# Will this change to a Trainium2 kernel pass its check?

The kernel runs 3 model parts in a row (gptneo, yuan, nllbd) on the 8 cores of one Trainium2 chip. It is written with Tile and Bass and kept as a source tree under src/, which a build step joins into one file. The check builds it, runs it in the instruction-level simulator with the race detector on, and compares the outputs with a reference. The source before the change passes.

## The change

~~~diff
--- a/src/common/arena.py
+++ b/src/common/arena.py
@@ -36,7 +36,8 @@
     )),
     (E, 8192, (*((f"turn{i}", [128, 256], F32) for i in (1, 2, 3, 4)),)),
     (E, 8192, (
-        ("p0", [128, 128, 8], BF16), ("p1", [128, 128, 8], BF16), ("pd0", [128, 8, 128], BF16), ("pd1", [128, 8, 128], BF16),
+        ("p0", [128, 128], F32), ("p1", [128, 128], F32), ("pn", [128, 256], BF16), ("pt", [128, 256], BF16),
+        ("pd", [128, 8, 256], BF16),
     )),
     (E, 8192, (("y1_all", [128, 8, 256], BF16),)),
     (E + 8192, 16384, (("spread", [128, 8, 1024], BF16),)),
@@ -53,8 +54,7 @@
         ("w_o", [128, 16, 256], BF16), ("cos", [128, 128], F32), ("sin", [128, 64], F32),
         ("ms", [128, 1], F32), ("rs", [128, 1], F32), ("q16", [128, 256], BF16), ("v16", [128, 256], BF16),
         ("s_new", [128, 2], F32), ("p_new", [128, 2], F32), ("shift", [128, 2], F32), ("sum", [128, 2], F32), ("tot", [128, 2], F32),
-        ("of8", [128, 8], F32), ("mask", [128, 128], F32), ("inv0", [128, 128], BF16), ("inv1", [128, 128], BF16),
-        ("diag0", [128, 128], BF16), ("diag1", [128, 128], BF16),
+        ("own8", [128, 8], F32), ("rsq", [128, 1], F32), ("diag0", [128, 128], BF16), ("diag1", [128, 128], BF16),
         ("mixt", [128, 256], BF16), ("mixes", [128, 8, 256], BF16), ("y1", [128, 256], BF16),
         ("gb3f", [128, 6, 8], F32), ("own3", [7, 128], BF16), ("wide3", [2, 1024], BF16), ("up3", [4, 128], BF16),
     )),
--- a/src/common/consts.py
+++ b/src/common/consts.py
@@ -11,18 +11,15 @@
     k.pool.memset(at["mhalf"][:, :], -0.5).then_inc(boot, 1)
     k.pool.memset(at["ones"][:, :], 1.0).then_inc(boot, 1)
     k.pool.wait_ge(boot, 4)
-    k.pool.tensor_copy(at["perm"][:, :].rearrange("p (j g i) -> p j g i", j=4, i=2), at["ident"][:, :].rearrange("p (g j i) -> p j g i", j=4, i=2)).then_inc(boot, 1)
-    k.pool.tensor_copy(at["unperm"][:, :].rearrange("p (g j i) -> p g j i", j=4, i=2), at["ident"][:, :].rearrange("p (j g i) -> p g j i", j=4, i=2)).then_inc(boot, 1)
+    k.pool.tensor_copy(at["perm"][:, :].rearrange("p (f g) -> p f g", f=4), at["ident"][:, :].rearrange("p (g f) -> p f g", f=4)).then_inc(boot, 1)
+    k.pool.tensor_copy(at["unperm"][:, :].rearrange("p (g f) -> p g f", f=4), at["ident"][:, :].rearrange("p (f g) -> p g f", f=4)).then_inc(boot, 1)
 def later(k):
-    at, mask = k.at, k.sem["mask"]
+    at = k.at
     k.dve.memset(at["spread"][:, :, :], 0.0).then_inc(k.sem["spread"], 1)
     k.dve.wait_ge(k.sem["boot"], BOOT)
     k.dve.tensor_reduce(
-        at["of8"][:, :], at["ident"][:, :].rearrange("q (p f) -> q f p", f=8), axis=k.x_axis, op=OP.add
-    ).then_inc(mask, 1)
-    k.dve.wait_ge(mask, 1)
-    of8 = at["of8"][:, :].rearrange("p (j i) -> p j i", i=2).unsqueeze(2).broadcast_to([128, 4, 16, 2])
-    k.dve.tensor_copy(at["mask"][:, :].rearrange("p (j g i) -> p j g i", j=4, i=2), of8).then_inc(mask, 1)
+        at["own8"][:, :], at["ident"][:, :].rearrange("q (c p) -> q c p", c=8), axis=k.x_axis, op=OP.add
+    ).then_inc(k.sem["mask"], 1)
 def causal(k, neg):
     mask = k.at["causal"]
     k.pool.memset(mask[:, :], 0.0).then_inc(k.sem["causal"], 1)
--- a/src/common/names.py
+++ b/src/common/names.py
@@ -9,7 +9,7 @@
     "sum_pe", "sum_act", "sum_dve",
     "got_parts", "got_y0t", "got_y0",
     "kt_pe", "kt_act", "kt_dve", "rms", "qkv_pe", "qkv_act", "rot_dve", "qt_pe", "spread",
-    "sc_pe", "pt_pe", "soft_dve0", "soft_act0", "soft_dve1", "soft_act1", "pv_pe", "mix_act", "w_o", "o_pe", "o_act",
+    "sc_pe", "soft_dve", "soft_act", "pv_pe", "mix_act", "w_o", "o_pe", "o_act",
     "got_mix", "got_y1",
     "small3", "pick", "causal", "mem_pe", "mem_act", "mem_dve", "ln", "ln_pe", "ln_act", "ln_dve", "proj_pe", "proj_act", "proj_dve",
     "at_pe", "at_dve", "at_act", "mix3", "merge_pe", "merge", "mlp_pe", "mlp_act", "mlp_dve", "own3", "fin_pe", "fin_dve",
--- a/src/nllbd/memory.py
+++ b/src/nllbd/memory.py
@@ -6,15 +6,14 @@
     for i in range(config.MEM_LOADS, config.MEM_LOADS + 5):
         k.pe.wait_ge(sem[f"ring{i % RING}"], LOAD * (i // RING + 1))
     k.pe.wait_ge(sem["pick"], 1)
-    k.pe.wait_ge(sem["soft_act0"], 2)
-    k.pe.wait_ge(sem["soft_act1"], 2)
-    k.pe.wait_ge(sem["soft_dve0"], 8)
+    k.pe.wait_ge(sem["kt_act"], 16)
+    k.pe.wait_ge(sem["kt_dve"], 16)
     for a in range(3):
         if a == 2:
             k.pe.wait_ge(sem["mem_act"], 1)
-        pe.transposes(k, a % 2, [at["mem"][:, a, t::8] for t in range(8)]).then_inc(sem["mem_pe"], 1)
+        pe.transposes(k, 4 + a % 2, [at["mem"][:, a, t::8] for t in range(8)]).then_inc(sem["mem_pe"], 1)
         out = at["memt"][:, :, a * 128 : a * 128 + 128]
-        tile = k.bank16(a % 2).rearrange("p (t n) -> p t n", t=8)
+        tile = k.bank16(4 + a % 2).rearrange("p (t n) -> p t n", t=8)
         if a % 2:
             k.dve.wait_ge(sem["mem_pe"], a + 1)
             k.dve.tensor_copy(out, tile).then_inc(sem["mem_dve"], 1)
@@ -24,7 +23,7 @@
     k.pe.wait_ge(sem["mem_act"], 2)
     k.pe.wait_ge(sem["mem_dve"], 1)
     everything = slice(0, 128)
-    keys = k.bank[4][:, 0:384]
+    keys = k.bank[6][:, 0:384]
     pe.chain(k, keys, [(at["w_ck"][:, t, :], at["memt"][:, t, :]) for t in range(8)], stop=False, skip_group_check=True)
     for a in range(3):
         row = bias.along_partitions(k, at["own3"], 4, everything)
@@ -33,10 +32,10 @@
     for a in range(3):
         pairs = [(at["memt"][:, t, a * 128 : a * 128 + 128], at["w_cv"][:, t, :]) for t in range(8)]
         pairs.append(bias.along_columns(k, at["own3"], 5, everything))
-        mm = pe.chain(k, k.bank[5][:, a * 128 : a * 128 + 128], pairs)
+        mm = pe.chain(k, k.bank[7][:, a * 128 : a * 128 + 128], pairs)
     mm.then_inc(sem["mem_pe"], 1)
     k.act.wait_ge(sem["mem_pe"], 4)
     k.act.activation(at["kct"][:, :], keys, ACT.Copy).then_inc(sem["mem_act"], 1)
     k.dve.wait_ge(sem["mem_pe"], 5)
-    k.dve.tensor_copy(at["vc"][:, :], k.bank[5][:, 0:384]).then_inc(sem["mem_dve"], 1)
+    k.dve.tensor_copy(at["vc"][:, :], k.bank[7][:, 0:384]).then_inc(sem["mem_dve"], 1)
 
--- a/src/schedule.py
+++ b/src/schedule.py
@@ -10,9 +10,8 @@
 from src.yuan import load as yuan_load
 def store(k):
     flat = [k.at[f"y{i}_all"][:, :, :].rearrange("p a c -> p (a c)") for i in range(3)]
-    rows = k.outs[0][:, :].rearrange("(g j i) c -> j g i c", j=4, i=2)
-    for j in range(4):
-        k.act.dma_start(rows[j, :, :, :], flat[0][32 * j : 32 * j + 32, :])
+    for f in range(4):
+        k.act.dma_start(k.outs[0][f::4, :], flat[0][32 * f : 32 * f + 32, :])
     k.sp.dma_start(k.outs[2][:, :], flat[2])
     k.sp.dma_start(k.outs[1][:, :], flat[1])
 def gptneo_layer(k):
@@ -42,12 +41,9 @@
             keys.emit(k, n)
         if n >= 2:
             scores.emit(k, n - 2)
-        if n == 20:
-            soft.emit(k, 0)
-    soft.emit(k, 1)
+    soft.emit(k)
     memory.emit(k)
-    for h in range(2):
-        values.emit(k, h)
+    values.emit(k)
     output.emit(k)
 def nllbd_layer(k):
     at, sem = k.at, k.sem
--- a/src/yuan/keys.py
+++ b/src/yuan/keys.py
@@ -2,13 +2,14 @@
 from src.common.names import ACT, LOAD, RING
 from src.yuan import config
 def emit(k, n):
-    at, sem, i = k.at, k.sem, config.KEY_LOADS + n
+    at, sem, i, bank = k.at, k.sem, config.KEY_LOADS + n, 4 + n % 4
     k.pe.wait_ge(sem[f"ring{i % RING}"], LOAD * (i // RING + 1))
-    k.pe.wait_ge(sem["kt_dve" if n % 2 else "kt_act"], n // 2)
+    if n >= 4:
+        k.pe.wait_ge(sem["kt_dve" if n % 2 else "kt_act"], n // 2 - 1)
     tiles = [at["kv"][:, n, r * 128 : r * 128 + 128] for r in range(8)]
-    pe.transposes(k, 6 + n % 2, tiles).then_inc(sem["kt_pe"], 1)
-    out = at["kt"][:, n, :].rearrange("p (f r c) -> p f r c", f=8, r=8)
-    tile = k.bank16(6 + n % 2).rearrange("p (r c f) -> p f r c", f=8, r=8)
+    pe.transposes(k, bank, tiles).then_inc(sem["kt_pe"], 1)
+    out = at["kt"][:, n, :].rearrange("p (c r s) -> p c r s", c=8, r=8)
+    tile = k.bank16(bank).rearrange("p (r c s) -> p c r s", c=8, r=8)
     if n % 2:
         k.dve.wait_ge(sem["kt_pe"], n + 1)
         k.dve.tensor_copy(out, tile).then_inc(sem["kt_dve"], 1)
--- a/src/yuan/load.py
+++ b/src/yuan/load.py
@@ -1,6 +1,5 @@
-def block(past, n):
-    head = past[:, n // 16, :, :].rearrange("(g f) (p r) e -> g p f (r e)", f=8, r=8)
-    return head[n % 16, :, :, :]
+def blocks(past):
+    return past[:, :, :, :].rearrange("(g f) h (p r) e -> g (f h p) (r e)", f=4, r=8)
 def projections(k):
     out = []
     for c, n in enumerate("qkv"):
@@ -8,11 +7,11 @@
         out += [(k.at["w_qkv"][:, c, r : r + 2, :], src[:, r : r + 2, :], None) for r in (0, 2, 4, 6)]
     return out
 def keys(k):
-    past = k.ins["yuan_k_past"][:, :, :, :]
-    return [(k.at["kv"][:, n, :], block(past, n), None if n else ("got_y0t", 16)) for n in range(32)]
+    past = blocks(k.ins["yuan_k_past"])
+    return [(k.at["kv"][:, n, :], past[n, :, :], None if n else ("got_y0t", 16)) for n in range(32)]
 def values(k):
-    past = k.ins["yuan_v_past"][:, :, :, :]
-    return [(k.at["kv"][:, n, :], block(past, n), ("kt_pe", n + 1)) for n in range(32)]
+    past = blocks(k.ins["yuan_v_past"])
+    return [(k.at["kv"][:, n, :], past[n, :, :], ("kt_pe", n + 1)) for n in range(32)]
 def small(k):
     cos, sin = k.ins["yuan_cos"][0:1, :], k.ins["yuan_sin"][0:1, :]
     return [(k.at["turns"][:, 64 * i : 64 * i + 64], src) for i, src in enumerate((cos, cos, sin))]
--- a/src/yuan/output.py
+++ b/src/yuan/output.py
@@ -2,11 +2,11 @@
 from src.common.names import ACT
 def emit(k):
     at, sem = k.at, k.sem
-    k.pool.wait_ge(sem["mix_act"], 2)
+    k.pool.wait_ge(sem["mix_act"], 1)
     exchange.gather(k, at["mixes"][:, :, :], at["mixt"][:, :], "got_mix")
     k.pe.wait_ge(sem["w_o"], 16 * 4)
     k.pe.wait_ge(sem["qkv_act"], 1)
-    acc = k.bank[0][:, 0:256]
+    acc = k.bank[3][:, 0:256]
     k.pe.matmul(acc, at["unperm"][:, :], at["y0"][:, :], start=True, stop=False)
     k.pe.wait_ge(sem["got_mix"], exchange.ALL)
     for t in range(16):
--- a/src/yuan/project.py
+++ b/src/yuan/project.py
@@ -11,6 +11,8 @@
     ).then_inc(sem["rms"], 1)
     k.pool.wait_ge(sem["rms"], 2)
     k.pool.tensor_tensor(at["rs"][:, :], at["ms"][:, :], at["mhalf"][:, :], OP.pow).then_inc(sem["rms"], 1)
+    k.dve.wait_ge(sem["rms"], 3)
+    k.dve.tensor_scalar(at["rsq"][:, :], at["rs"][:, :], config.SCALE, None, op0=OP.mult).then_inc(sem["rms"], 1)
     k.pe.wait_ge(sem["got_y0t"], exchange.ALL)
     for t in range(16):
         xt = at["msgs0"][:, t // 2, t % 2 * 64 : t % 2 * 64 + 64].bitcast(BF16)
--- a/src/yuan/rotate.py
+++ b/src/yuan/rotate.py
@@ -1,11 +1,10 @@
 from src.common.names import OP
 SPREAD, SCORE = 9, 13
-def products(k, bank, t1, t2):
+def products(k, bank, rs, t1, t2):
     at, d = k.at, k.sem["rot_dve"]
     x = bank[:, 0:256].rearrange("p (h t e) -> p h t e", h=2, t=2)
     cos = at["cos"][:, :].unsqueeze(1).broadcast_to([128, 2, 128])
     sin = at["sin"][:, :].unsqueeze(1).broadcast_to([128, 2, 64])
-    rs = at["rs"][:, 0:1]
     k.dve.scalar_tensor_tensor(t1, bank[:, 0:256].rearrange("p (h e) -> p h e", h=2), rs, cos, OP.mult, OP.mult).then_inc(d, 1)
     k.dve.scalar_tensor_tensor(t2[:, :, 0, :], x[:, :, 1, :], rs, sin, OP.mult, OP.mult).then_inc(d, 1)
     k.dve.scalar_tensor_tensor(t2[:, :, 1, :], x[:, :, 0, :], rs, sin, OP.mult, OP.mult).then_inc(d, 1)
@@ -17,9 +16,9 @@
     at, sem, d = k.at, k.sem, k.sem["rot_dve"]
     split = lambda name: at[name][:, :].rearrange("p (h t e) -> p h t e", h=2, t=2)
     k.dve.wait_ge(sem["vec_dve"], 3)
-    k.dve.wait_ge(sem["rms"], 3)
+    k.dve.wait_ge(sem["rms"], 4)
     k.dve.wait_ge(sem["qkv_pe"], 1)
-    products(k, k.bank[3], at["turn1"][:, :].rearrange("p (h e) -> p h e", h=2), split("turn2"))
+    products(k, k.bank[3], at["rsq"][:, 0:1], at["turn1"][:, :].rearrange("p (h e) -> p h e", h=2), split("turn2"))
     k.dve.wait_ge(d, 3)
     halves(k, split("q16"), split("turn1"), split("turn2"))
     k.pe.wait_ge(d, 5)
@@ -28,7 +27,7 @@
             k.bank16(2)[:, h * 128 : h * 128 + 128], at["q16"][:, h * 128 : h * 128 + 128], at["ident"][:, :]
         ).then_inc(sem["qt_pe"], 1)
     k.dve.wait_ge(sem["qkv_pe"], 2)
-    products(k, k.bank[4], at["turn3"][:, :].rearrange("p (h e) -> p h e", h=2), split("turn4"))
+    products(k, k.bank[4], at["rs"][:, 0:1], at["turn3"][:, :].rearrange("p (h e) -> p h e", h=2), split("turn4"))
     k.dve.wait_ge(sem["qt_pe"], 2)
     k.dve.wait_ge(sem["spread"], 1)
     k.dve.tensor_copy(at["spread"][:, :, 0::33], k.bank16(2)[:, 0:256].rearrange("p (w m) -> p w m", m=32)).then_inc(d, 1)
--- a/src/yuan/scores.py
+++ b/src/yuan/scores.py
@@ -1,17 +1,17 @@
 from src.yuan import rotate
 def emit(k, n):
-    at, sem, h, g = k.at, k.sem, n // 16, n % 16
+    at, sem = k.at, k.sem
     if n == 0:
         k.pe.wait_ge(sem["rot_dve"], rotate.SPREAD)
     k.pe.wait_ge(sem["kt_dve" if n % 2 else "kt_act"], n // 2 + 1)
-    for m in (2 * g, 2 * g + 1):
-        for j in range(4):
-            f = 2 * j + m % 2
+    for h in range(2):
+        for f in range(4):
+            c = 2 * f + h
             mm = k.pe.matmul(
-                k.bank[h][32 * j : 32 * j + 32, 0:128],
-                at["spread"][:, 4 * h + j, m * 32 : m * 32 + 32], at["kt"][:, n, f * 128 : f * 128 + 128],
-                start=m == 0, stop=m == 31, tile_position=(0, 32 * j),
+                k.bank[h][32 * f : 32 * f + 32, 0:128],
+                at["spread"][:, 4 * h + f, n * 32 : n * 32 + 32], at["kt"][:, n, c * 128 : c * 128 + 128],
+                start=n == 0, stop=n == 31, tile_position=(0, 32 * f),
             )
-    if g == 15:
-        mm.then_inc(sem["sc_pe"], 1)
+        if n == 31:
+            mm.then_inc(sem["sc_pe"], 1)
 
--- a/src/yuan/soft.py
+++ b/src/yuan/soft.py
@@ -1,44 +1,39 @@
 from src.common import softmax
 from src.common.names import ACT, OP
-from src.yuan import config, rotate
-def emit(k, h):
-    at, sem, d, a = k.at, k.sem, k.sem[f"soft_dve{h}"], k.sem[f"soft_act{h}"]
-    new, shift, tot = at["s_new"][:, h : h + 1], at["shift"][:, h : h + 1], at["tot"][:, h : h + 1]
-    p8, scale = at[f"p{h}"], config.SCALE
-    scores = k.bank[h][:, 0:128]
-    k.dve.wait_ge(sem["sc_pe"], h + 1)
+from src.yuan import rotate
+EXPANDED, DIAGONAL = 17, 19
+def emit(k):
+    at, sem, d, a = k.at, k.sem, k.sem["soft_dve"], k.sem["soft_act"]
+    col = lambda name, h: at[name][:, h : h + 1]
+    scores = [k.bank[h][:, 0:128] for h in range(2)]
     k.dve.wait_ge(sem["rot_dve"], rotate.SCORE)
-    k.dve.reduce_max(shift, scores, axis=k.x_axis).then_inc(d, 1)
-    k.dve.wait_ge(d, 1)
-    k.dve.tensor_scalar(shift, shift, new, -scale, op0=OP.max, op1=OP.mult).then_inc(d, 1)
-    k.act.wait_ge(d, 2)
-    softmax.exp(k, p8[:, :, :], scores.unsqueeze(2).broadcast_to([128, 128, 8]), shift, scale, at["sum"][:, h : h + 1], a)
-    k.act.activation(at["p_new"][:, h : h + 1], new, ACT.Exp, bias=shift, scale=scale).then_inc(a, 1)
-    k.dve.wait_ge(a, 2)
-    k.dve.tensor_scalar(
-        tot, at["sum"][:, h : h + 1], 0.125, at["p_new"][:, h : h + 1], op0=OP.mult, op1=OP.add
-    ).then_inc(d, 1)
-    k.dve.wait_ge(d, 3)
-    k.dve.reciprocal(tot, tot).then_inc(d, 1)
-    k.dve.wait_ge(d, 4)
-    k.dve.tensor_scalar(at[f"inv{h}"][:, :], at["ident"][:, :], tot, None, op0=OP.mult).then_inc(d, 1)
-    k.dve.tensor_scalar(
-        at[f"diag{h}"][:, :], at["unperm"][:, :], at["p_new"][:, h : h + 1], tot,
-        op0=OP.mult, op1=OP.mult,
-    ).then_inc(d, 1)
-    k.pe.wait_ge(d, 5)
-    for r in range(8):
-        mm = k.pe.matmul(
-            k.bank[4 + 2 * h + r // 4][:, r % 4 * 128 : r % 4 * 128 + 128],
-            p8[:, r * 16 : r * 16 + 16, :].rearrange("p a b -> p (a b)"), at[f"inv{h}"][:, :],
-        )
-        if r % 4 == 3:
-            mm.then_inc(sem["pt_pe"], 1)
-    k.dve.wait_ge(sem["mask"], 2)
-    for half in range(2):
-        k.dve.wait_ge(sem["pt_pe"], 2 * h + half + 1)
-        k.dve.tensor_tensor(
-            at[f"pd{h}"][:, 4 * half : 4 * half + 4, :], k.bank[4 + 2 * h + half][:, :].rearrange("p (r c) -> p r c", r=4),
-            at["mask"][:, :].unsqueeze(1).broadcast_to([128, 4, 128]), OP.mult,
+    for h in range(2):
+        k.dve.wait_ge(sem["sc_pe"], h + 1)
+        k.dve.reduce_max(col("shift", h), scores[h], axis=k.x_axis).then_inc(d, 1)
+    for h in range(2):
+        k.dve.wait_ge(d, h + 1)
+        k.dve.tensor_scalar(col("shift", h), col("shift", h), col("s_new", h), -1.0, op0=OP.max, op1=OP.mult).then_inc(d, 1)
+    for h in range(2):
+        k.act.wait_ge(d, h + 3)
+        softmax.exp(k, at[f"p{h}"][:, :], scores[h], col("shift", h), 1.0, col("sum", h), a)
+        k.act.activation(col("p_new", h), col("s_new", h), ACT.Exp, bias=col("shift", h)).then_inc(a, 1)
+    k.dve.wait_ge(a, 4)
+    k.dve.tensor_tensor(at["tot"][:, :], at["sum"][:, :], at["p_new"][:, :], OP.add).then_inc(d, 1)
+    k.dve.wait_ge(d, 5)
+    k.dve.reciprocal(at["tot"][:, :], at["tot"][:, :]).then_inc(d, 1)
+    k.dve.wait_ge(d, 6)
+    for h in range(2):
+        out = at["pn"][:, :].rearrange("p (r h s) -> p h r s", r=8, h=2)[:, h, :, :]
+        k.dve.tensor_scalar(
+            out, at[f"p{h}"][:, :].rearrange("p (r s) -> p r s", r=8), col("tot", h), None, op0=OP.mult
+        ).then_inc(d, 1)
+    k.dve.wait_ge(d, 8)
+    k.dve.transpose(at["pt"][:, :], at["pn"][:, :]).then_inc(d, 1)
+    k.dve.wait_ge(d, 9)
+    for c in range(8):
+        k.dve.tensor_scalar(at["pd"][:, c, :], at["pt"][:, :], at["own8"][:, c : c + 1], None, op0=OP.mult).then_inc(d, 1)
+    for h in range(2):
+        k.dve.tensor_scalar(
+            at[f"diag{h}"][:, :], at["unperm"][:, :], col("p_new", h), col("tot", h), op0=OP.mult, op1=OP.mult
         ).then_inc(d, 1)
 
--- a/src/yuan/values.py
+++ b/src/yuan/values.py
@@ -1,26 +1,26 @@
 from src.common.names import ACT, LOAD, RING
-from src.yuan import config
-def emit(k, h):
+from src.yuan import config, soft
+def emit(k):
     at, sem = k.at, k.sem
-    bank = k.bank[2 + h]
-    k.pe.wait_ge(sem["qkv_act"], 1)
-    k.pe.wait_ge(sem[f"soft_dve{h}"], 6)
-    k.pe.matmul(
-        bank[:, 0:128], at["v16"][:, h * 128 : h * 128 + 128], at[f"diag{h}"][:, :], start=True, stop=False,
-        skip_group_check=True,
-    )
-    k.pe.wait_ge(sem[f"soft_dve{h}"], 8)
-    for g in range(16):
-        i = config.VALUE_LOADS + 16 * h + g
+    mix = k.bank[2][:, 0:256].rearrange("p (h g f) -> p g f h", h=2, f=4)
+    k.pe.wait_ge(sem["soft_dve"], soft.EXPANDED)
+    for g in range(32):
+        i = config.VALUE_LOADS + g
         k.pe.wait_ge(sem[f"ring{i % RING}"], LOAD * (i // RING + 1))
         for r in range(8):
-            weights = at[f"pd{h}"][:, r, :].rearrange("p (j g i) -> p j g i", j=4, i=2)
-            mm = k.pe.matmul(
-                bank[:, 8 * g : 8 * g + 8].rearrange("p (j i) -> p j i", i=2),
-                at["kv"][:, 16 * h + g, r * 128 : r * 128 + 128], weights[:, :, g, :],
-                start=False, stop=g == 15 and r == 7, skip_group_check=True,
+            weights = at["pd"][:, :, r * 32 + g].rearrange("p (f h) -> p f h", h=2)
+            k.pe.matmul(
+                mix[:, g, :, :], at["kv"][:, g, r * 128 : r * 128 + 128], weights,
+                start=g == 0 and r == 0, stop=False, skip_group_check=True,
             )
+    k.pe.wait_ge(sem["qkv_act"], 1)
+    k.pe.wait_ge(sem["soft_dve"], soft.DIAGONAL)
+    for h in range(2):
+        mm = k.pe.matmul(
+            k.bank[2][:, h * 128 : h * 128 + 128], at["v16"][:, h * 128 : h * 128 + 128], at[f"diag{h}"][:, :],
+            start=False, stop=h == 1, skip_group_check=True,
+        )
     mm.then_inc(sem["pv_pe"], 1)
-    k.act.wait_ge(sem["pv_pe"], h + 1)
-    k.act.activation(at["mixt"][:, h * 128 : h * 128 + 128], bank[:, 0:128], ACT.Copy).then_inc(sem["mix_act"], 1)
+    k.act.wait_ge(sem["pv_pe"], 1)
+    k.act.activation(at["mixt"][:, :], k.bank[2][:, 0:256], ACT.Copy).then_inc(sem["mix_act"], 1)
 
~~~

## Review

The diff alters arena.py, consts.py, names.py, memory.py, schedule.py and the yuan folder. This look opens arena.py: at which offsets do p0, p1, pd0, y1_all, spread and their neighbours lie?

~~~text
$ cat -n src/common/arena.py | sed -n '1,72p'
1	from math import prod
2	from src.common.names import BF16, F32
3	BASE, END = 16512, 229344
4	A = BASE
5	B = A + 65536
6	D = B + 65536
7	E = D + 24576
8	LANES = (
9	    (A, 65536, (("w_up", [128, 16, 1024], BF16), ("w_down", [128, 8, 2048], BF16))),
10	    (B + 40960, 24576, (
11	        ("x", [128, 2048], BF16), ("h", [128, 2048], BF16), ("ht", [128, 16, 128], BF16),
12	        ("hidt", [128, 8, 128], BF16), ("part", [128, 8, 256], BF16), ("parts", [128, 8, 256], BF16),
13	        ("b_up", [1, 1024], BF16),
14	    )),
15	    (B + 40960, 512, (("y0sq", [128, 256], BF16),)),
16	    (A, 65536, (("kv", [128, 32, 1024], BF16),)),
17	    (B, 65536, (("kt", [128, 32, 1024], BF16),)),
18	    (B, 2048, (("gb3", [6, 1024], BF16),)),
19	    (D, 24576, (("w_qkv", [128, 3, 8, 512], BF16),)),
20	    (D, 24576, (
21	        ("mem", [128, 3, 1024], BF16), ("memt", [128, 8, 384], BF16), ("w_ck", [128, 8, 128], BF16),
22	        ("w_cv", [128, 8, 128], BF16), ("kct", [128, 384], BF16), ("vc", [128, 384], BF16),
23	        ("pick", [8, 8, 128], BF16), ("causal", [128, 128], BF16),
24	    )),
25	    (B, 65536, (
26	        ("w_att", [128, 4, 8, 128], BF16), ("w_out", [128, 2, 8, 1024], BF16), ("w_up3", [128, 8, 512], BF16),
27	        ("w_down3", [128, 4, 1024], BF16),
28	    )),
29	    (A, 65536, (
30	        ("h3", [128, 1024], BF16), ("ht3", [128, 8, 128], BF16), ("stats3", [128, 2, 6], F32), ("mv3", [128, 2], F32),
31	        ("rstd3", [128, 1], F32), ("qkt", [128, 256], BF16), ("qct", [128, 128], BF16), ("v3", [128, 128], BF16),
32	        ("p3", [128, 2, 384], F32), ("pn3", [128, 2, 384], BF16), ("pt3", [128, 2, 384], BF16), ("shift3", [128, 2], F32),
33	        ("tot3", [128, 2], F32), ("mixt3", [128, 128], BF16), ("mixtc", [128, 128], BF16), ("x2", [128, 1024], F32),
34	        ("x3", [128, 1024], F32), ("hidt3", [128, 512], BF16), ("part3", [128, 8, 128], BF16), ("x3_own", [128, 128], F32),
35	        ("y2", [128, 128], BF16),
36	    )),
37	    (E, 8192, (*((f"turn{i}", [128, 256], F32) for i in (1, 2, 3, 4)),)),
38	    (E, 8192, (
39	        ("p0", [128, 128, 8], BF16), ("p1", [128, 128, 8], BF16), ("pd0", [128, 8, 128], BF16), ("pd1", [128, 8, 128], BF16),
40	    )),
41	    (E, 8192, (("y1_all", [128, 8, 256], BF16),)),
42	    (E + 8192, 16384, (("spread", [128, 8, 1024], BF16),)),
43	    (E + 8192, 16384, (
44	        ("mixes3", [128, 8, 128], BF16), ("mixesc", [128, 8, 128], BF16), ("parts3", [128, 8, 128], BF16),
45	        ("y2_all", [128, 8, 128], BF16),
46	    )),
47	    (E + 24576, END - E - 24576, (
48	        ("ident", [128, 128], BF16), ("perm", [128, 128], BF16), ("unperm", [128, 128], BF16), ("ones", [1, 128], BF16), ("mhalf", [128, 1], F32),
49	        ("gb_rows", [32, 128], BF16), ("gb", [128, 32], F32), ("b_down", [1, 256], BF16),
50	        ("g_next", [1, 256], BF16), ("turns", [1, 192], BF16), ("g_next32", [128, 2], F32), ("stats", [128, 4, 6], F32), ("mv", [128, 2], F32),
51	        ("rstd", [128, 1], F32), ("x_own", [128, 256], BF16), ("y0", [128, 256], BF16),
52	        ("msg0", [128, 129], F32), ("msgs0", [128, 8, 129], F32), ("y0_all", [128, 8, 256], BF16),
53	        ("w_o", [128, 16, 256], BF16), ("cos", [128, 128], F32), ("sin", [128, 64], F32),
54	        ("ms", [128, 1], F32), ("rs", [128, 1], F32), ("q16", [128, 256], BF16), ("v16", [128, 256], BF16),
55	        ("s_new", [128, 2], F32), ("p_new", [128, 2], F32), ("shift", [128, 2], F32), ("sum", [128, 2], F32), ("tot", [128, 2], F32),
56	        ("of8", [128, 8], F32), ("mask", [128, 128], F32), ("inv0", [128, 128], BF16), ("inv1", [128, 128], BF16),
57	        ("diag0", [128, 128], BF16), ("diag1", [128, 128], BF16),
58	        ("mixt", [128, 256], BF16), ("mixes", [128, 8, 256], BF16), ("y1", [128, 256], BF16),
59	        ("gb3f", [128, 6, 8], F32), ("own3", [7, 128], BF16), ("wide3", [2, 1024], BF16), ("up3", [4, 128], BF16),
60	    )),
61	)
62	def spots():
63	    out = {}
64	    for base, room, tensors in LANES:
65	        at = base
66	        for name, shape, dtype in tensors:
67	            out[name] = (at, shape, dtype)
68	            at += -(-prod(shape[1:]) * (4 if dtype == F32 else 2) // 32) * 32
69	        assert at <= base + room, (tensors[0][0], at - base, room)
70	    return out
71	def place(nc, name, offset, shape, dtype):
72	    return nc.alloc_sbuf_tensor_at(name, shape, dtype, offset=offset)
~~~

The lanes show p0, p1, pn, pt and pd at E would take 512+512+512+512+4096=6144 of 8192 bytes. This look opens src/schedule.py: in what order do the layers and their parts emit instructions?

~~~text
$ cat -n src/schedule.py | sed -n '1,80p'
1	from src.common import bias, consts, exchange, stream
2	from src.gptneo import down, finish, load, norm, up
3	from src.nllbd import attend, memory, merge, mlp, project as nllbd_project
4	from src.nllbd import config as nllbd
5	from src.nllbd import finish as nllbd_finish
6	from src.nllbd import load as nllbd_load
7	from src.nllbd import norm as nllbd_norm
8	from src.nllbd import vectors as nllbd_vectors
9	from src.yuan import keys, output, project, rotate, scores, soft, values, vectors
10	from src.yuan import load as yuan_load
11	def store(k):
12	    flat = [k.at[f"y{i}_all"][:, :, :].rearrange("p a c -> p (a c)") for i in range(3)]
13	    rows = k.outs[0][:, :].rearrange("(g j i) c -> j g i c", j=4, i=2)
14	    for j in range(4):
15	        k.act.dma_start(rows[j, :, :, :], flat[0][32 * j : 32 * j + 32, :])
16	    k.sp.dma_start(k.outs[2][:, :], flat[2])
17	    k.sp.dma_start(k.outs[1][:, :], flat[1])
18	def gptneo_layer(k):
19	    stream.batch(k, "rows", load.rows(k), k.act)
20	    stream.batch(k, "small", load.small(k), k.act)
21	    loads = load.up(k) + yuan_load.projections(k) + load.down(k) + yuan_load.keys(k) + nllbd_load.memory(k)
22	    stream.feed(k, 0, loads + yuan_load.values(k) + nllbd_load.loads(k))
23	    consts.make(k)
24	    norm.emit(k)
25	    stream.batch(k, "cos", yuan_load.small(k), k.pool)
26	    stream.batch(k, "small3", nllbd_load.small(k), k.pool)
27	    consts.later(k)
28	    up.emit(k)
29	    down.emit(k)
30	    vectors.emit(k)
31	    nllbd_vectors.emit(k)
32	    finish.emit(k)
33	def yuan_layer(k):
34	    project.emit(k)
35	    rotate.emit(k)
36	    bias.make(k)
37	    consts.causal(k, nllbd.NEG)
38	    stream.batch(k, "w_o", yuan_load.w_o(k), k.pool)
39	    exchange.gather(k, k.at["y0_all"][:, :, :], k.at["y0"][:, :], "got_y0")
40	    for n in range(34):
41	        if n < 32:
42	            keys.emit(k, n)
43	        if n >= 2:
44	            scores.emit(k, n - 2)
45	        if n == 20:
46	            soft.emit(k, 0)
47	    soft.emit(k, 1)
48	    memory.emit(k)
49	    for h in range(2):
50	        values.emit(k, h)
51	    output.emit(k)
52	def nllbd_layer(k):
53	    at, sem = k.at, k.sem
54	    x = at["y1_all"][:, 0:4, :].rearrange("p a c -> p (a c)")
55	    k.dve.wait_ge(sem["got_y1"], exchange.ALL)
56	    k.pe.wait_ge(sem["got_y1"], exchange.ALL)
57	    k.pe.wait_ge(sem["causal"], 2)
58	    nllbd_norm.emit(k, 0, x)
59	    nllbd_project.own(k)
60	    k.pe.wait_ge(sem["proj_act"], 1)
61	    k.pe.wait_ge(sem["proj_dve"], 1)
62	    attend.emit(k, 0, at["qkt"][:, 0:128], at["qkt"][:, 128:256], [at["v3"]], at["mixt3"][:, :], at["mixes3"][:, :, :], "got_mix3")
63	    merge.emit(k, 0, at["mixes3"], "got_mix3", x, at["x2"])
64	    nllbd_norm.emit(k, 1, at["x2"])
65	    nllbd_project.cross(k)
66	    k.pe.wait_ge(sem["proj_act"], 2)
67	    vc = [at["vc"][:, j * 128 : j * 128 + 128] for j in range(3)]
68	    attend.emit(k, 1, at["qct"][:, :], at["kct"][:, :], vc, at["mixtc"][:, :], at["mixesc"][:, :, :], "got_mixc")
69	    merge.emit(k, 1, at["mixesc"], "got_mixc", at["x2"], at["x3"])
70	    nllbd_finish.own_columns(k)
71	    nllbd_norm.emit(k, 2, at["x3"])
72	    mlp.up(k)
73	    mlp.down(k)
74	    nllbd_finish.emit(k)
75	def run(k):
76	    with k.tc.tile_critical(name="layers"):
77	        gptneo_layer(k)
78	        yuan_layer(k)
79	        nllbd_layer(k)
80	        k.pool.wait_ge(k.sem["sent"], 9 * exchange.SENT)
~~~

Schedule.py runs rotate and bias.make before keys, and the diff lets keys.py start on bank 4 with the ring wait but no kt_act or kt_dve wait for n below 4. This look reads rotate.py: who reads banks 3 and 4, and when?

~~~text
$ cat -n src/yuan/rotate.py | sed -n '1,42p'
1	from src.common.names import OP
2	SPREAD, SCORE = 9, 13
3	def products(k, bank, t1, t2):
4	    at, d = k.at, k.sem["rot_dve"]
5	    x = bank[:, 0:256].rearrange("p (h t e) -> p h t e", h=2, t=2)
6	    cos = at["cos"][:, :].unsqueeze(1).broadcast_to([128, 2, 128])
7	    sin = at["sin"][:, :].unsqueeze(1).broadcast_to([128, 2, 64])
8	    rs = at["rs"][:, 0:1]
9	    k.dve.scalar_tensor_tensor(t1, bank[:, 0:256].rearrange("p (h e) -> p h e", h=2), rs, cos, OP.mult, OP.mult).then_inc(d, 1)
10	    k.dve.scalar_tensor_tensor(t2[:, :, 0, :], x[:, :, 1, :], rs, sin, OP.mult, OP.mult).then_inc(d, 1)
11	    k.dve.scalar_tensor_tensor(t2[:, :, 1, :], x[:, :, 0, :], rs, sin, OP.mult, OP.mult).then_inc(d, 1)
12	def halves(k, out, t1, t2):
13	    d = k.sem["rot_dve"]
14	    k.dve.tensor_tensor(out[:, :, 0, :], t1[:, :, 0, :], t2[:, :, 0, :], OP.subtract).then_inc(d, 1)
15	    k.dve.tensor_tensor(out[:, :, 1, :], t1[:, :, 1, :], t2[:, :, 1, :], OP.add).then_inc(d, 1)
16	def emit(k):
17	    at, sem, d = k.at, k.sem, k.sem["rot_dve"]
18	    split = lambda name: at[name][:, :].rearrange("p (h t e) -> p h t e", h=2, t=2)
19	    k.dve.wait_ge(sem["vec_dve"], 3)
20	    k.dve.wait_ge(sem["rms"], 3)
21	    k.dve.wait_ge(sem["qkv_pe"], 1)
22	    products(k, k.bank[3], at["turn1"][:, :].rearrange("p (h e) -> p h e", h=2), split("turn2"))
23	    k.dve.wait_ge(d, 3)
24	    halves(k, split("q16"), split("turn1"), split("turn2"))
25	    k.pe.wait_ge(d, 5)
26	    for h in range(2):
27	        k.pe.transpose(
28	            k.bank16(2)[:, h * 128 : h * 128 + 128], at["q16"][:, h * 128 : h * 128 + 128], at["ident"][:, :]
29	        ).then_inc(sem["qt_pe"], 1)
30	    k.dve.wait_ge(sem["qkv_pe"], 2)
31	    products(k, k.bank[4], at["turn3"][:, :].rearrange("p (h e) -> p h e", h=2), split("turn4"))
32	    k.dve.wait_ge(sem["qt_pe"], 2)
33	    k.dve.wait_ge(sem["spread"], 1)
34	    k.dve.tensor_copy(at["spread"][:, :, 0::33], k.bank16(2)[:, 0:256].rearrange("p (w m) -> p w m", m=32)).then_inc(d, 1)
35	    k.dve.wait_ge(d, 8)
36	    halves(k, split("turn1"), split("turn3"), split("turn4"))
37	    k.dve.wait_ge(d, 11)
38	    k.dve.tensor_tensor(at["turn2"][:, :], at["q16"][:, :], at["turn1"][:, :], OP.mult).then_inc(d, 1)
39	    k.dve.wait_ge(d, 12)
40	    k.dve.tensor_reduce(
41	        at["s_new"][:, :], at["turn2"][:, :].rearrange("p (h e) -> p h e", h=2), axis=k.x_axis, op=OP.add
42	    ).then_inc(d, 1)
~~~

The order in schedule.py puts project.emit before rotate.emit. This look reads project.py: which banks do the q, k and v projections write, who reads them, and which semaphore counts mark those reads?

~~~text
$ cat -n src/yuan/project.py | sed -n '1,27p'
1	from src.common import exchange
2	from src.common.names import ACT, BF16, LOAD, OP, RING
3	from src.yuan import config
4	def emit(k):
5	    at, sem = k.at, k.sem
6	    k.dve.wait_ge(sem["got_y0t"], exchange.ALL)
7	    k.dve.tensor_reduce(at["ms"][:, :], at["msgs0"][:, :, 128], axis=k.x_axis, op=OP.add).then_inc(sem["rms"], 1)
8	    k.dve.wait_ge(sem["rms"], 1)
9	    k.dve.tensor_scalar(
10	        at["ms"][:, :], at["ms"][:, :], 1.0 / config.WIDTH, config.EPS, op0=OP.mult, op1=OP.add
11	    ).then_inc(sem["rms"], 1)
12	    k.pool.wait_ge(sem["rms"], 2)
13	    k.pool.tensor_tensor(at["rs"][:, :], at["ms"][:, :], at["mhalf"][:, :], OP.pow).then_inc(sem["rms"], 1)
14	    k.pe.wait_ge(sem["got_y0t"], exchange.ALL)
15	    for t in range(16):
16	        xt = at["msgs0"][:, t // 2, t % 2 * 64 : t % 2 * 64 + 64].bitcast(BF16)
17	        for c in range(3):
18	            i = config.W_LOADS + 4 * c + t // 4
19	            if t % 4 == 0:
20	                k.pe.wait_ge(sem[f"ring{i % RING}"], LOAD * (i // RING + 1))
21	            w = at["w_qkv"][:, c, t // 2, t % 2 * 256 : t % 2 * 256 + 256]
22	            mm = k.pe.matmul(k.bank[3 + c][:, 0:256], xt, w, start=t == 0, stop=t == 15)
23	            if t == 15:
24	                mm.then_inc(sem["qkv_pe"], 1)
25	    k.act.wait_ge(sem["rms"], 3)
26	    k.act.wait_ge(sem["qkv_pe"], 3)
27	    k.act.activation(at["v16"][:, :], k.bank[5][:, 0:256], ACT.Copy, scale=at["rs"][:, :]).then_inc(sem["qkv_act"], 1)
~~~

Rotate line 31 has DVE read bank 4 at rot_dve 6 to 8, and project line 27 has ACT read bank 5, while PE waits only for rot_dve 5 at rotate line 25. The hazards so far are keys 0 and 1 overwriting banks 4 and 5, and the narrow start in bank 2. How does stream.feed wait?

~~~text
$ cat -n src/common/stream.py | sed -n '1,12p'
1	from src.common.names import LOAD, RING
2	AHEAD = 6
3	def feed(k, first, loads):
4	    for i, (dst, src, gate) in enumerate(loads, first):
5	        if gate:
6	            k.sp.wait_ge(k.sem[gate[0]], gate[1])
7	        if i >= AHEAD:
8	            k.sp.wait_ge(k.sem[f"ring{(i - AHEAD) % RING}"], LOAD * ((i - AHEAD) // RING + 1))
9	        k.sp.dma_start(dst, src).then_inc(k.sem[f"ring{i % RING}"], LOAD)
10	def batch(k, sem, loads, engine):
11	    for dst, src in loads:
12	        engine.dma_start(dst, src).then_inc(k.sem[sem], 16)
~~~

Rotate and project show rot_dve and qkv_act as the counts that mark the reads of banks 4 and 5. This look lists the lines of src that name them or got_y0t: does any PE wait stand ahead of keys 0 and 1?

~~~text
$ grep -rnE 'rot_dve|qkv_act|got_y0t|qkv_pe|kt_act|kt_dve|kt_pe' src
src/gptneo/finish.py:33:    exchange.gather(k, at["msgs0"][:, :, :], at["msg0"][:, :], "got_y0t")
src/nllbd/load.py:15:    out = [(k.at["mem"][:, a, :], mem[:, a, :], ("qkv_pe", 3)) for a in range(3)]
src/common/bias.py:2:    k.pool.wait_ge(k.sem["qkv_pe"], 3)
src/common/names.py:10:    "got_parts", "got_y0t", "got_y0",
src/common/names.py:11:    "kt_pe", "kt_act", "kt_dve", "rms", "qkv_pe", "qkv_act", "rot_dve", "qt_pe", "spread",
src/yuan/soft.py:10:    k.dve.wait_ge(sem["rot_dve"], rotate.SCORE)
src/yuan/output.py:8:    k.pe.wait_ge(sem["qkv_act"], 1)
src/yuan/values.py:6:    k.pe.wait_ge(sem["qkv_act"], 1)
src/yuan/project.py:6:    k.dve.wait_ge(sem["got_y0t"], exchange.ALL)
src/yuan/project.py:14:    k.pe.wait_ge(sem["got_y0t"], exchange.ALL)
src/yuan/project.py:24:                mm.then_inc(sem["qkv_pe"], 1)
src/yuan/project.py:26:    k.act.wait_ge(sem["qkv_pe"], 3)
src/yuan/project.py:27:    k.act.activation(at["v16"][:, :], k.bank[5][:, 0:256], ACT.Copy, scale=at["rs"][:, :]).then_inc(sem["qkv_act"], 1)
src/yuan/scores.py:5:        k.pe.wait_ge(sem["rot_dve"], rotate.SPREAD)
src/yuan/scores.py:6:    k.pe.wait_ge(sem["kt_dve" if n % 2 else "kt_act"], n // 2 + 1)
src/yuan/rotate.py:4:    at, d = k.at, k.sem["rot_dve"]
src/yuan/rotate.py:13:    d = k.sem["rot_dve"]
src/yuan/rotate.py:17:    at, sem, d = k.at, k.sem, k.sem["rot_dve"]
src/yuan/rotate.py:21:    k.dve.wait_ge(sem["qkv_pe"], 1)
src/yuan/rotate.py:30:    k.dve.wait_ge(sem["qkv_pe"], 2)
src/yuan/load.py:12:    return [(k.at["kv"][:, n, :], block(past, n), None if n else ("got_y0t", 16)) for n in range(32)]
src/yuan/load.py:15:    return [(k.at["kv"][:, n, :], block(past, n), ("kt_pe", n + 1)) for n in range(32)]
src/yuan/keys.py:7:    k.pe.wait_ge(sem["kt_dve" if n % 2 else "kt_act"], n // 2)
src/yuan/keys.py:9:    pe.transposes(k, 6 + n % 2, tiles).then_inc(sem["kt_pe"], 1)
src/yuan/keys.py:13:        k.dve.wait_ge(sem["kt_pe"], n + 1)
src/yuan/keys.py:14:        k.dve.tensor_copy(out, tile).then_inc(sem["kt_dve"], 1)
src/yuan/keys.py:16:        k.act.wait_ge(sem["kt_pe"], n + 1)
src/yuan/keys.py:17:        k.act.activation(out, tile, ACT.Copy).then_inc(sem["kt_act"], 1)
~~~

The grep shows scores.py line 5 as the first PE wait for rot_dve after rotate line 25, and stream.feed plus load.py line 12 gate key loads by got_y0t and ring alone. This look asks lib/concourse: which library files name the race detector?

~~~text
$ grep -rnE '[Rr]ace.?(detect|cond|check)|happens.before|vector.?clock' lib/concourse
(library or docs, not printed)
~~~

The diff narrows the start flag in values.py to eight columns of bank 2. This look asks docs: what does a matmul with the start flag do to the rest of its PSUM bank?

~~~text
$ grep -rnE 'zero.?region|pending.?zero|has_written|start=(True|False)|start flag|skip_group_check' docs
(library or docs, not printed)
~~~

The PSUM page (02-psum.md lines 105 to 173) says a start clears the bits of the whole bank in the touched quadrants, which favours the narrow start; the library grep pointed to race_detector.pyi. This look reads that stub: what does the detector track, and is PSUM included?

~~~text
$ cat -n lib/concourse/race_detector.pyi | sed -n '1,80p'
(library or docs, not printed)
~~~

The stub race_detector.pyi lines 44 to 49 name a bank conflict where the accesses of two engines to the same bank, in the same quadrant of 32 partitions, are left unordered. This look asks docs: what ordering counts inside a PSUM bank?

~~~text
$ grep -rnE 'PsumBankConflict|PSUM_COLLISION|tile_critical.*(order|sync|wait|semaphore)|[Rr]ace detect' docs/trainium-docs
(library or docs, not printed)
~~~

The PSUM page (02-psum.md line 206) says the simulator's race detector reports unordered accesses of two engines to one bank within one 32-partition quadrant. The lines above leave open whether another gate of the sync queue could follow rot_dve. This look lists the gates in gptneo/load.py, whose loads lie ahead of the keys: on which semaphores do they wait?

~~~text
$ grep -rnE 'def |return|out|None|\("' src/gptneo/load.py
5:def up(k):
6:    x, w = k.ins["gptneo_x"][:, :], k.ins["gptneo_w_up"][:, :].rearrange("(t p) n -> p t n", p=128)
7:    out = [(k.at["x"][:, c], x[:, c], None) for c in HALVES]
8:    return out + [(k.at["w_up"][:, t, :], w[:, t, :], None) for t in range(16)]
9:def down(k):
10:    w = k.ins["gptneo_w_down"][:, :].rearrange("(t p) n -> p t n", p=128)
11:    return [(k.at["w_down"][:, j, c], w[:, j, c], None) for j in range(8) for c in HALVES]
12:def rows(k):
14:    return [
15:        (k.at["gb_rows"][0:16, :], g.rearrange("(t p) -> t p", p=128)),
16:        (k.at["gb_rows"][16:32, :], b.rearrange("(t p) -> t p", p=128)),
18:def small(k):
21:    return [
~~~

Gptneo/load.py has gates of None. The overlap of pd (bytes 2048 to 6144 of lane E) with y1_all (0 to 4096 of lane E) is still open. This look reads src/yuan/output.py: what must every core have finished before y1 is gathered into y1_all?

~~~text
$ cat -n src/yuan/output.py | sed -n '1,20p'
1	from src.common import exchange
2	from src.common.names import ACT
3	def emit(k):
4	    at, sem = k.at, k.sem
5	    k.pool.wait_ge(sem["mix_act"], 2)
6	    exchange.gather(k, at["mixes"][:, :, :], at["mixt"][:, :], "got_mix")
7	    k.pe.wait_ge(sem["w_o"], 16 * 4)
8	    k.pe.wait_ge(sem["qkv_act"], 1)
9	    acc = k.bank[0][:, 0:256]
10	    k.pe.matmul(acc, at["unperm"][:, :], at["y0"][:, :], start=True, stop=False)
11	    k.pe.wait_ge(sem["got_mix"], exchange.ALL)
12	    for t in range(16):
13	        mm = k.pe.matmul(
14	            acc, at["mixes"][:, t // 2, t % 2 * 128 : t % 2 * 128 + 128], at["w_o"][:, t, :], start=False, stop=t == 15
15	        )
16	    mm.then_inc(sem["o_pe"], 1)
17	    k.act.wait_ge(sem["o_pe"], 1)
18	    k.act.activation(at["y1"][:, :], acc, ACT.Copy).then_inc(sem["o_act"], 1)
19	    k.pool.wait_ge(sem["o_act"], 1)
20	    exchange.gather(k, at["y1_all"][:, :, :], at["y1"][:, :], "got_y1")
~~~

The PSUM page says unordered accesses of two engines to one bank within one 32-partition quadrant are reported, and no semaphore orders the PE writes of banks 4 and 5 after the DVE and ACT reads, so a data race follows from the lines read.

## Verdict

1. The change widens the key transposes from banks 6 and 7 to banks 4 to 7 and drops the kt_act/kt_dve wait of keys.py for n below 4, so key blocks 0 and 1 write banks 4 and 5.
2. Before, banks 6 and 7 were apart from the projections in banks 3 to 5 (project.py line 22).
3. Now rotate.py line 31 reads bank 4 on DVE at rot_dve 6 to 8, but the last PE wait ahead of keys is rot_dve 5 (line 25). PE's next rot_dve wait, SPREAD, stands in scores, emitted after key block 2. Project.py line 27 reads bank 5 on ACT; PE waits for qkv_act in output and values, both after the keys. Ring waits follow DMAs whose gates (load.py line 12, gptneo/load.py) are got_y0t or None. Nothing orders these pairs, and the PSUM page says the detector reports such a pair. This weighs most and likely fires.
4. Closed: bank 2's narrow start clears the whole bank's bits; memory's banks 4 to 7 follow kt_act 16 and kt_dve 16; bank 3 follows rot_dve 5; pd against y1_all is ordered by got_mix; soft counts come to 17 and 19.
5. Open: own8 lost its mask wait, likely harmless; the transpose's build limits were not seen.

Forecast: data race.

## The check

~~~text
tile_stack_gptneo_yuan_nllbd.py: 39 modules, 1022 lines
E   concourse.bass_interp.WorkerRaceCondition: Worker process crashed during simulation: 1 (exit code 1), 2 (exit code 1), 3 (exit code 1), 4 (exit code 1), 5 (exit code 1), 6 (exit code 1), 7 (exit code 1), 8 (exit code 1)
E   Worker 1 raised bass_rust.PsumBankConflict: PSUM bank conflict (core 0): DVE READ(bank4) and the earlier PE WRITE(bank4) both use PSUM bank 4, partitions 0-31, and nothing orders them: the earlier instruction is PE instruction #261 and engine DVE is only synchronized with PE instructions through #255. Two engines may not access one 2048-byte PSUM bank within the same 32-partition quadrant at the same time, reads included and whether or not their bytes overlap (here partitions 0-127 on PE and 0-127 on DVE): the bank is one single-ported RAM per partition and the hardware does not arbitrate. On trn2 the NEFF runs to completion and NRT reports TRAINIUM_NC_ERROR_TYPE_PSUM_COLLISION (NRT_EXEC_COMPLETED_WITH_ERR, code 1004), a colliding read can return corrupted data and a colliding Activation or DVE write is mostly dropped; measured for every pairing of a PE write, an Activation read or write and a DVE read or write in one block, clean across quadrants and across banks. Order the two with a semaphore wait, or put them on different banks. (neuron-cc's scheduler fences such pairs, in a 
E   Prior Instruction I-1046 :  PE Matmult out=[dt.bfloat16@bank4_set+256:[[1024, 128], [1, 128]]] in=[dt.bfloat16@timed_kernel/ident_156_set:[[128, 128], [1, 128]], dt.bfloat16@timed_kernel/kv_104_set+256:[[32768, 128], [1, 128]]] start_tensor_calc=True stop_tensor_calc=True is_transpose=True tile_size=(128, 128) tile_position=(0, 0)  layer=timed_kernel
E   Current Instruction I-1017 : DVE TensorScalarPtr wait:S[qkv_pe]>=2 out=[dt.float32@timed_kernel/turn3_143_set:[[256, 128], [1, 256]]] in=[dt.float32@bank4_set:[[512, 128], [1, 256]], dt.float32@timed_kernel/rs_179_set:[[1, 128], [1, 1]], dt.float32@timed_kernel/cos_176_set:[[128, 128], [0, 2], [1, 128]]] op0=AluOpType.mult reverse0=False op1=AluOpType.mult reverse1=False apply_transpose=False is_tensor_scalar_addr=False is_scalar_tensor_tensor=True is_tensor_tensor_scan=False negate_second_output=False  update:S[rot_dve]++1 layer=timed_kernel
E   Prior WRITE AP: PhysicalAccessPattern(ap=[[1024, 128], [1, 128]], offset=256, dtype=dt.bfloat16, dynamic_ap_info=None, memref='bank4', memsetref='bank4_set', shape_register=None, bass_ap=None)
E   Current READ AP: PhysicalAccessPattern(ap=[[512, 128], [1, 256]], offset=0, dtype=dt.float32, dynamic_ap_info=None, memref='bank4', memsetref='bank4_set', shape_register=None, bass_ap=None)
E   Prior Instruction Traceback:
E     File "test_sim_stack_gptneo_yuan_nllbd.py", line 1161, in test_tile_stack_gptneo_yuan_nllbd
E       _rtest()
E     File "test_sim_stack_gptneo_yuan_nllbd.py", line 867, in test_tile_stack_gptneo_yuan_nllbd
E       _ret = tile_stack_gptneo_yuan_nllbd_kernel(tc, ins, outs)
E     File "src/main.py:13, in tile_stack_gptneo_yuan_nllbd_kernel
E       schedule__run(k)
E     File "src/schedule.py:74, in schedule__run
E       schedule__yuan_layer(k)
E     File "src/schedule.py:41, in schedule__yuan_layer
E       yuan_keys__emit(k, n)
E     File "src/yuan/keys.py:10, in yuan_keys__emit
E       common_pe__transposes(k, bank, tiles).then_inc(sem["kt_pe"], 1)
E     File "src/common/pe.py:7, in common_pe__transposes
E       mm = k.pe.transpose(k.bank16(bank)[:, n * 128 : n * 128 + 128], tile, k.at["ident"][:, :])
E   Current Instruction Traceback:
E     File "test_sim_stack_gptneo_yuan_nllbd.py", line 1161, in test_tile_stack_gptneo_yuan_nllbd
E       _rtest()
E     File "test_sim_stack_gptneo_yuan_nllbd.py", line 867, in test_tile_stack_gptneo_yuan_nllbd
E       _ret = tile_stack_gptneo_yuan_nllbd_kernel(tc, ins, outs)
E     File "src/main.py:13, in tile_stack_gptneo_yuan_nllbd_kernel
E       schedule__run(k)
E     File "src/schedule.py:74, in schedule__run
E       schedule__yuan_layer(k)
E     File "src/schedule.py:34, in schedule__yuan_layer
E       yuan_rotate__emit(k)
E     File "src/yuan/rotate.py:30, in yuan_rotate__emit
E       yuan_rotate__products(k, k.bank[4], at["rs"][:, 0:1], at["turn3"][:, :].rearrange("p (h e) -> p h e", h=2), split("turn4"))
E     File "src/yuan/rotate.py:8, in yuan_rotate__products
E       k.dve.scalar_tensor_tensor(t1, bank[:, 0:256].rearrange("p (h e) -> p h e", h=2), rs, cos, common_names__OP.mult, common_names__OP.mult).then_inc(d, 1)
E   (The other workers' errors are in this exception's `raised`, and on stderr.)
1 failed
~~~

## Finding the cause

The output answers that the first report is a PsumBankConflict on bank 4, between keys.py line 10 on PE and rotate.py line 30 on DVE. This look reads the changed keys.py: where can a wait stand ahead of the first transposes?

~~~text
$ cat -n src/yuan/keys.py | sed -n '1,18p'
1	from src.common import pe
2	from src.common.names import ACT, LOAD, RING
3	from src.yuan import config
4	def emit(k, n):
5	    at, sem, i, bank = k.at, k.sem, config.KEY_LOADS + n, 4 + n % 4
6	    k.pe.wait_ge(sem[f"ring{i % RING}"], LOAD * (i // RING + 1))
7	    if n >= 4:
8	        k.pe.wait_ge(sem["kt_dve" if n % 2 else "kt_act"], n // 2 - 1)
9	    tiles = [at["kv"][:, n, r * 128 : r * 128 + 128] for r in range(8)]
10	    pe.transposes(k, bank, tiles).then_inc(sem["kt_pe"], 1)
11	    out = at["kt"][:, n, :].rearrange("p (c r s) -> p c r s", c=8, r=8)
12	    tile = k.bank16(bank).rearrange("p (r c s) -> p c r s", c=8, r=8)
13	    if n % 2:
14	        k.dve.wait_ge(sem["kt_pe"], n + 1)
15	        k.dve.tensor_copy(out, tile).then_inc(sem["kt_dve"], 1)
16	    else:
17	        k.act.wait_ge(sem["kt_pe"], n + 1)
18	        k.act.activation(out, tile, ACT.Copy).then_inc(sem["kt_act"], 1)
~~~

This look searches check.log for the errors the workers raised: do they name bank 4, bank 5 or another memory?

~~~text
$ grep -rnE 'PsumBankConflict|RaceCondition:|SemaphoreRace|raised bass_rust' check.log
477:E   concourse.bass_interp.WorkerRaceCondition: Worker process crashed during simulation: 1 (exit code 1), 2 (exit code 1), 3 (exit code 1), 4 (exit code 1), 5 (exit code 1), 6 (exit code 1), 7 (exit code 1), 8 (exit code 1)
478:E   Worker 1 raised bass_rust.PsumBankConflict: PSUM bank conflict (core 0): DVE READ(bank4) and the earlier PE WRITE(bank4) both use PSUM bank 4, partitions 0-31, and nothing orders them: the earlier instruction is PE instruction #261 and engine DVE is only synchronized with PE instructions through #255. Two engin
~~~

This look lists the uses of rot_dve and qkv_act in the changed tree: at which counts are the reads of banks 4 and 5 done, and does either chain depend on the keys?

~~~text
$ grep -rnE 'rot_dve|qkv_act|"rms"|qt_pe|own8' src
src/common/arena.py:57:        ("own8", [128, 8], F32), ("rsq", [128, 1], F32), ("diag0", [128, 128], BF16), ("diag1", [128, 128], BF16),
src/common/names.py:11:    "kt_pe", "kt_act", "kt_dve", "rms", "qkv_pe", "qkv_act", "rot_dve", "qt_pe", "spread",
src/common/consts.py:21:        at["own8"][:, :], at["ident"][:, :].rearrange("q (c p) -> q c p", c=8), axis=k.x_axis, op=OP.add
src/yuan/soft.py:9:    k.dve.wait_ge(sem["rot_dve"], rotate.SCORE)
src/yuan/soft.py:34:        k.dve.tensor_scalar(at["pd"][:, c, :], at["pt"][:, :], at["own8"][:, c : c + 1], None, op0=OP.mult).then_inc(d, 1)
src/yuan/output.py:8:    k.pe.wait_ge(sem["qkv_act"], 1)
src/yuan/values.py:16:    k.pe.wait_ge(sem["qkv_act"], 1)
src/yuan/project.py:7:    k.dve.tensor_reduce(at["ms"][:, :], at["msgs0"][:, :, 128], axis=k.x_axis, op=OP.add).then_inc(sem["rms"], 1)
src/yuan/project.py:8:    k.dve.wait_ge(sem["rms"], 1)
src/yuan/project.py:11:    ).then_inc(sem["rms"], 1)
src/yuan/project.py:12:    k.pool.wait_ge(sem["rms"], 2)
src/yuan/project.py:13:    k.pool.tensor_tensor(at["rs"][:, :], at["ms"][:, :], at["mhalf"][:, :], OP.pow).then_inc(sem["rms"], 1)
src/yuan/project.py:14:    k.dve.wait_ge(sem["rms"], 3)
src/yuan/project.py:15:    k.dve.tensor_scalar(at["rsq"][:, :], at["rs"][:, :], config.SCALE, None, op0=OP.mult).then_inc(sem["rms"], 1)
src/yuan/project.py:27:    k.act.wait_ge(sem["rms"], 3)
src/yuan/project.py:29:    k.act.activation(at["v16"][:, :], k.bank[5][:, 0:256], ACT.Copy, scale=at["rs"][:, :]).then_inc(sem["qkv_act"], 1)
src/yuan/scores.py:5:        k.pe.wait_ge(sem["rot_dve"], rotate.SPREAD)
src/yuan/rotate.py:4:    at, d = k.at, k.sem["rot_dve"]
src/yuan/rotate.py:12:    d = k.sem["rot_dve"]
src/yuan/rotate.py:16:    at, sem, d = k.at, k.sem, k.sem["rot_dve"]
src/yuan/rotate.py:19:    k.dve.wait_ge(sem["rms"], 4)
src/yuan/rotate.py:28:        ).then_inc(sem["qt_pe"], 1)
src/yuan/rotate.py:31:    k.dve.wait_ge(sem["qt_pe"], 2)
~~~

The looks show worker 1's message naming bank 4 (the other workers' messages are not printed), bank 4 read by rot_dve 8 and bank 5 by qkv_act 1, with both chains emitted ahead of the keys and on no key count. The question is whether a PE wait on rot_dve 8 ahead of key block 0 and on qkv_act 1 ahead of key block 1 cures the conflict.

The message names PsumBankConflict on bank 4: the PE transposes of keys.py line 10 write it while DVE's first product of rotate.py line 30 reads it. The change set bank to 4 + n % 4 and put the wait under n >= 4 (keys.py lines 5 and 7), so block 0 writes bank 4. PE was last ordered behind rot_dve 5 (the halves of q); the three products of bank 4 are counts 6, 7 and 8. After the two q transposes PE goes to block 0 with only the ring wait of keys.py line 6 between. The message shows DVE synchronized with PE only through #255, with the write at #261. Bank 5 has the same gap: block 1 writes it, and ACT's v16 copy (project.py line 29, qkv_act 1) reads it with no PE wait between.

~~~diff
--- a/src/yuan/keys.py
+++ b/src/yuan/keys.py
@@ -4,6 +4,10 @@
 def emit(k, n):
     at, sem, i, bank = k.at, k.sem, config.KEY_LOADS + n, 4 + n % 4
     k.pe.wait_ge(sem[f"ring{i % RING}"], LOAD * (i // RING + 1))
+    if n == 0:
+        k.pe.wait_ge(sem["rot_dve"], 8)
+    if n == 1:
+        k.pe.wait_ge(sem["qkv_act"], 1)
     if n >= 4:
         k.pe.wait_ge(sem["kt_dve" if n % 2 else "kt_act"], n // 2 - 1)
     tiles = [at["kv"][:, n, r * 128 : r * 128 + 128] for r in range(8)]
~~~

The conflicts on banks 4 and 5 should go, since PE writes each one after its last projection read. No cycle arises: neither count depends on a key block. The kernel likely passes; the largest doubt left is the own8 read in soft.py without its own wait.

~~~text
tile_stack_gptneo_yuan_nllbd.py: 39 modules, 1026 lines
Relative error of output 0 in the simulator: 2.730e-03
Relative error of output 1 in the simulator: 3.980e-03
Relative error of output 2 in the simulator: 6.486e-03
1 passed
~~~

## Why

The change let src/yuan/keys.py transpose into banks 4 to 7 instead of 6 and 7. Key block 0 writes bank 4, which DVE reads in src/yuan/rotate.py at counts 6 to 8 of rot_dve, while PE had waited only for count 5. The failing run's printed message, worker 1's, reports PsumBankConflict between such a transpose and the first of these reads. Block 1 writes bank 5, which ACT reads for v16, with no PE wait on qkv_act between; no printed message names bank 5. The waits for rot_dve 8 and qkv_act 1 were added together and the check passed, so the runs do not isolate the second.

In these runs, key transposes held in banks apart from the projections, or with PE waiting for the projection reads of banks 4 and 5, and failed in banks 4 to 7 without those waits.

Read before the verdict: src/common/arena.py:1-72, src/schedule.py:1-80, src/yuan/rotate.py:1-42, src/yuan/project.py:1-27, src/common/stream.py:1-12, lib/concourse/race_detector.pyi:1-80, src/yuan/output.py:1-20.
